# Will this change to a Trainium2 kernel pass its check?

The kernel runs 3 model parts in a row (retnet, hunyuan, clip) on the 8 cores of one Trainium2 chip. It is written with Tile and Bass and kept as a source tree under src/, which a build step joins into one file. The check builds it, runs it in the instruction-level simulator with the race detector on, and compares the outputs with a reference. The source before the change passes.

## The change

~~~diff
--- a/src/common/handover.py
+++ b/src/common/handover.py
@@ -2,9 +2,12 @@
 from src.common.names import BF, CORES, P
 def rows_to_all(block, rows, mine, slot, cols=slice(None), read=None):
     return block.broadcast(rows[:, :, cols], mine[:, cols], slot, read=read)
-def own_rows(block, own, mine, slot, run):
-    tiles, n = mine.shape[1], mine.shape[2]
-    return block.broadcast(own, mine, slot, rearrange="R (S j) t f -> S (t j) R f", sizes={"j": run, "t": tiles, "f": n})
+def own_rows(block, own, tiles, slot, run):
+    def build(me):
+        mine = slice(me.core * run, (me.core + 1) * run)
+        places = [own[t * run:(t + 1) * run, :] for t in range(len(tiles))]
+        return [move(ALL_ENGINES, [([x[mine, 0:own.shape[1]]], [me.dst(at, me.core)]) for x, at in zip(tiles, places)])]
+    block.send(slot, build, ALL_ENGINES, list(tiles), [own], popcount(ALL_ENGINES))
 def rows_to_dies(block, tokens, at, mine, slot, run):
     half = P // 2
     def build(me):
--- a/src/common/memory.py
+++ b/src/common/memory.py
@@ -15,7 +15,7 @@
 place("retnet", 160512, recv=24576, tail=24704)
 place("retnet", "retnet.sends", y=3072)
 place("hunyuan", "retnet.keep", w_o_a=16896, own=4096)
-place("hunyuan", "retnet.w_o", heads=8288, w_ck=2976, memx=4096, gap=512, hT=16896)
+place("hunyuan", "retnet.w_o", heads=8288, w_ck=2976, memx=4096, m2=512, hT=16896)
 place("hunyuan", "retnet.w_o", gathered=16896, part=5632)
 place("hunyuan", "hunyuan.part", w_o_b=14080, spare=1792)
 place("hunyuan", "hunyuan.w_mod01", xn=11264)
@@ -57,11 +57,11 @@
         h.w_mod01 h.w_qkv h.w_cv h.early h.m01 h.vectors""",
     "retnet rows": """
         fixed r.keep r.part r.rows r.small r.y r.w_down r.x1 r.recv r.tail
-        h.m01 h.xn h.w_qkv h.heads h.w_ck h.memx h.w_cv h.hT h.early h.vectors""",
+        h.m01 h.xn h.w_qkv h.heads h.w_ck h.memx h.m2 h.w_cv h.hT h.early h.vectors""",
     "hunyuan heads": """
-        fixed h.hT h.own h.heads h.w_ck h.memx h.m01 h.xn h.x h.w_qkv h.early h.w_mod2 h.w_cv h.kept_a h.kept_b h.vectors""",
+        fixed h.hT h.own h.heads h.w_ck h.memx h.m2 h.m01 h.xn h.x h.w_qkv h.early h.w_mod2 h.w_cv h.kept_a h.kept_b h.vectors""",
     "hunyuan attention": """
-        fixed h.w_o_a h.own h.heads h.w_ck h.memx h.m01 h.w_o_b h.pt h.mix h.w_co_b h.memT h.w_cv h.kept_a h.kept_b h.vectors""",
+        fixed h.w_o_a h.own h.heads h.w_ck h.memx h.m2 h.m01 h.w_o_b h.pt h.mix h.w_co_b h.memT h.w_cv h.kept_a h.kept_b h.vectors""",
     "hunyuan cross": "fixed h.w_o_a h.w_o_b h.w_cq h.w_co_a h.w_co_b h.cross h.second1 h.second2 h.x2tok h.kept_a h.kept_b h.vectors h.gathered",
     "hunyuan up": """
         fixed h.w_up h.gathered h.part h.w_down h.gate h.hid h.recv h.t4 h.xb h.u3 h.second2 h.x2tok h.kept_b h.vectors
--- a/src/hunyuan/config.py
+++ b/src/hunyuan/config.py
@@ -24,7 +24,7 @@
     }
 AREA_OF = {
     "cond": "early", "b01": "early", "bqkv": "early", "sil": "early", "part01": "early",
-    "hrows": "early", "m01": "m01", "mod01": "m01", "own": "own", "memx": "memx", "memT": "memT", "w_ck": "w_ck", "w_cv": "w_cv",
+    "hrows": "early", "m01": "m01", "mod01": "m01", "m2": "m2", "own": "own", "memx": "memx", "memT": "memT", "w_ck": "w_ck", "w_cv": "w_cv",
     "vrows": "vectors", "bckv": "vectors",
     "Kall": "kept_a", "Vall": "kept_a", "mixg": "kept_a", "kc": "kept_a", "vc": "kept_a", "x1T": "kept_a",
     "x1b": "kept_a", "mixT": "kept_a", "qT": "heads", "kT": "heads", "V": "heads", "hT": "hT",
--- a/src/hunyuan/layer.py
+++ b/src/hunyuan/layer.py
@@ -1,9 +1,10 @@
 from src.common.exchange import numbered
-from src.common.names import ACT, BF, rows
+from src.common.handover import own_rows
+from src.common.names import ACT, BF
 from src.common.order import known_at_end, open_gate, run_words
 from src.common.planner import Cost, act, mm
 from src.hunyuan.attn import alloc_attention, alloc_mix, exp_scores, first_max, max_row, score_max, share_mix, weigh_values
-from src.hunyuan.config import D, E, H, HALF, HT, KT, M_TXT, NT, OWN, SL
+from src.hunyuan.config import D, E, H, HALF, HT, KT, M_TXT, NT, OWN, RUN, SL
 from src.hunyuan.cross import (
     add_b_co, alloc_cross, co_part, cq_group, cq_norm, cross_scores, cross_turn, cross_values, text_gain, text_kv,
     text_norm, text_share, text_turn, turn_mix2,
@@ -20,7 +21,7 @@
 from src.hunyuan.vectors import setup_constants, turn_head_vectors, turn_vectors
 STEPS = {
     "t": turn_tiles, "s": ln_stats, "a": ln_apply, "q": qkv_matmul, "n": qkv_norm, "k": qk_turn, "h": turn_head_vectors,
-    "part": lambda L, _: part_mod2(L), "mod": lambda L, i=345: share_mod2(L) if i == 2 else share_mod345(L), "e": first_max,
+    "own": lambda L: own_tokens(L), "part": lambda L, _: part_mod2(L), "mod": lambda L, i=345: share_mod2(L) if i == 2 else share_mod345(L), "e": first_max,
     "E": exp_scores, "V": weigh_values, "M": score_max, "R": max_row, "X": share_mix,
     "w": lambda L, bank, n: L.warm_pe(bank, n), "memT": text_turn,
     "kv": text_kv, "kn": text_norm, "vec": turn_vectors, "f": finish_mod, "base": residual_base, "mix": turn_mix,
@@ -29,16 +30,19 @@
     "cq": cq_group, "bco": add_b_co, "cn": cq_norm, "cs": cross_scores, "cT": cross_turn, "cv": cross_values,
     "load": load_ffn, "sg": split_gate, "mT": turn_mix2, "co": co_part,
 }
+def early_exchanges(L):
+    L.m2 = L.tile("m2", [128, 8, KT])
+    return [L.m2], ["m2", "m2_read"]
 def open_first(L):
-    L.m2 = L.tile("m2", [128, 8, KT])
     L.m345 = L.tile("m345", [128, 8, 3 * KT])
     L.Kall = L.tile("Kall", [128, 8, 2, M_TXT], BF)
     L.Vall = L.tile("Vall", [128, 8, 2, 2, E + 1], BF)
     L.mixg = [L.tile(f"mixg{hf}", [HALF, 8, SL], BF) for hf in range(2)]
-    L.own = L.tile("own", [OWN, 8, 256], BF)
-    L.xown = rows(L.own[:])
-    landing = [L.m2, L.m345, L.Kall, L.Vall, *L.mixg, L.own]
-    L.block = L.exchange.open(landing, ["m2", "m345", "own", "k", "v", "mix0", "mix1"], stream="ffn")
+    L.own = L.tile("own", [OWN, D], BF)
+    landing = [L.m345, L.Kall, L.Vall, *L.mixg, L.own]
+    L.block = L.exchange.open(landing, ["m345", "own", "k", "v", "mix0", "mix1"], reads=1, stream="ffn")
+def own_tokens(L):
+    own_rows(L.block, L.own[:], L.x, "own", RUN)
 def prepare(L):
     alloc_qkv_phase(L)
     setup_constants(L)
--- a/src/hunyuan/mod.py
+++ b/src/hunyuan/mod.py
@@ -57,7 +57,9 @@
     L.part2 = L.tile("part2", [128, KT])
     mod_matvec(L, L.wm2, COLS[0:KT], L.part2[:])
 def share_mod2(L):
-    L.block.broadcast(L.m2[:], L.part2[:], "m2", repeat="R p t -> S p R t")
+    L.rows_block.broadcast(L.m2[:], L.part2[:], "m2", read="m2_read", repeat="R p t -> S p R t")
+def mod2_sent(L):
+    L.rows_block.wait_reads("m2_read", 1, [L.part2])
 def share_mod345(L):
     part = L.tile("part345", [128, 3 * KT])
     mod_matvec(L, L.wm345, COLS, part[:])
--- a/src/hunyuan/oproj.py
+++ b/src/hunyuan/oproj.py
@@ -9,7 +9,7 @@
     nc.vector.tensor_tensor(L.gb[:], L.modT[:, 0:KT], L.vecT[:, L.vcol["b_o"]:L.vcol["b_o"] + KT], ALU.mult)
     for m0, m1 in ((0, 6), (6, KT)):
         tp = L.bank("own", [128, 8, OWN], BF)
-        turn(nc, tp, [L.xown[:, 128 * m:128 * m + 128] for m in range(m0, m1)], L.ident)
+        turn(nc, tp, [L.own[:, 128 * m:128 * m + 128] for m in range(m0, m1)], L.ident)
         nc.vector.tensor_tensor(L.xpT[:, m0:m1, :], tp[:, 0:m1 - m0, :], each(L.gb[:, m0:m1], OWN), ALU.add)
 @scoped
 def turn_mix(L, hf):
--- a/src/hunyuan/plan.py
+++ b/src/hunyuan/plan.py
@@ -1,5 +1,5 @@
 ORDER_HEADS = """
-t01 D s2 a2 q0 Y4 s3 a3 n0 q1 Y5 stores t23 h n1 q2 k0 s4 a4 n2 q3 k1 s5 a5 n3 part2 w35 t45 own mod2 q4 k2 n4 q5 k3 n5
+t01 D s2 a2 q0 Y4 s3 a3 n0 q1 Y5 stores t23 h n1 q2 part2 mod2 k0 s4 a4 n2 q3 k1 s5 a5 n3 w35 t45 open q4 k2 n4 own q5 k3 n5
 e10 w63 k4 w62 k5
 """
 ORDER_ATTENTION = """
--- a/src/retnet/layer.py
+++ b/src/retnet/layer.py
@@ -53,11 +53,11 @@
     slots = [f"x1_{b}" for b in later] + numbered(part=NB) + [SENT] + slots
     L.ffn_block = L.exchange.open(landing, slots, stream="ffn")
     share_mix(L, NB - 1)
-def open_rows(L):
+def open_rows(L, landing, slots):
     L.ys = L.tile("ys", [P, NB, CW], BF)
     for b in range(NB):
         L.rows[b] = L.tile("rows", [P, CORES, CW], BF)
-    L.rows_block = L.exchange.open([*L.rows.values()], numbered(row=NB) + [SENT], stream="rows")
+    L.rows_block = L.exchange.open([*L.rows.values(), *landing], numbered(row=NB) + [SENT] + slots, stream="rows")
 def feed_forward(L, order):
     run_words(L, order, STEPS)
 
--- a/src/schedule.py
+++ b/src/schedule.py
@@ -3,14 +3,14 @@
 from src.hunyuan import layer as hunyuan
 from src.hunyuan import loads as hunyuan_loads
 from src.retnet import layer as retnet
-from src.common.handover import LeftOver, own_rows
+from src.common.handover import LeftOver
 from src.common.names import rows
 from src.common.order import known_at_end
 from src.clip.config import CHUNKS, Layer as Clip
 from src.clip.start import first_norm_rows
 from src.clip.vectors import spread_first_vectors
-from src.hunyuan.config import Layer as Hunyuan, RUN
-from src.hunyuan.mod import finish_mod01, matmuls_mod01, mod01_tiles, natural_log, share_mod01, silu_cond
+from src.hunyuan.config import Layer as Hunyuan
+from src.hunyuan.mod import finish_mod01, matmuls_mod01, mod01_tiles, mod2_sent, natural_log, share_mod01, silu_cond
 from src.hunyuan.qkv import alloc_heads, ln_apply, ln_stats
 from src.retnet.ffn import parts_sent, rows_sent, store_rows
 from src.retnet.plan import FFN_FIRST, FFN_LAST, FFN_SECOND, FFN_THIRD
@@ -36,7 +36,8 @@
     hunyuan_loads.prefetch_qkv(h, [r.x1r[b] for b in (1, 2, 3)])
     silu_cond(h)
     retnet.feed_forward(r, FFN_SECOND)
-    retnet.open_rows(r)
+    retnet.open_rows(r, *hunyuan.early_exchanges(h))
+    h.rows_block = r.rows_block
     alloc_heads(h)
     r.beside = matmuls_mod01(h)
     retnet.feed_forward(r, "X5 D0")
@@ -64,12 +65,12 @@
         hunyuan_loads.load_mod2(h, r.recv[5])
         for b in (3, 4, 5):
             store_rows(r, b)
-    def own(_):
+    def open_first(_):
         parts_sent(r)
+        rows_sent(r)
+        mod2_sent(h)
         hunyuan.open_first(h)
-        own_rows(h.block, h.own[:], r.ys[:], "own", RUN)
-        rows_sent(r)
-    hunyuan.heads(h, {"D": last_product, "Y": last_rows, "stores": last_stores, "own": own})
+    hunyuan.heads(h, {"D": last_product, "Y": last_rows, "stores": last_stores, "open": open_first})
 def hunyuan_to_clip(h, c):
     left = LeftOver(h.program, h.out)
     tokens = clip.token_tiles(c, hunyuan.D)
~~~

## Review

The diff moves m2 out of the hunyuan block into the retnet rows block and rewrites own_rows as a send of L.x slices. Starting from the schedule.py hunks: in what order do open_rows, alloc_heads, last_product, last_rows, last_stores and the hunyuan heads order run?

~~~text
$ cat -n src/schedule.py | sed -n '22,82p'
22	        h = Hunyuan(program, ins["hunyuan"], outs[1])
23	        hunyuan_loads.prefetch(h)
24	        retnet.last_mix(r)
25	        retnet_to_hunyuan(r, h)
26	        hunyuan.attention(h)
27	        hunyuan.output(h)
28	        hunyuan.cross(h)
29	        c = Clip(program, ins["clip"], outs[2])
30	        hunyuan_to_clip(h, c)
31	        program.exchange.close()
32	def retnet_to_hunyuan(r, h):
33	    mod01_tiles(h)
34	    retnet.open_ffn(r, [h.m01], ["m01"])
35	    retnet.feed_forward(r, FFN_FIRST)
36	    hunyuan_loads.prefetch_qkv(h, [r.x1r[b] for b in (1, 2, 3)])
37	    silu_cond(h)
38	    retnet.feed_forward(r, FFN_SECOND)
39	    retnet.open_rows(r)
40	    alloc_heads(h)
41	    r.beside = matmuls_mod01(h)
42	    retnet.feed_forward(r, "X5 D0")
43	    share_mod01(h, r.ffn_block, r.beside)
44	    hunyuan_loads.prefetch_text(h, r.x1r[5])
45	    r.beside = ()
46	    retnet.feed_forward(r, FFN_THIRD)
47	    hunyuan.prepare(h)
48	    h.x = [rows(r.rows[b][:]) for b in sorted(r.rows)]
49	    finish_mod01(h)
50	    h.neghalf = r.neghalf
51	    for tt, (up, down) in enumerate(FFN_LAST):
52	        retnet.feed_forward(r, up)
53	        ln_stats(h, tt)
54	        ln_apply(h, tt)
55	        retnet.feed_forward(r, down)
56	    natural_log(h)
57	    for b in (0, 1, 2):
58	        store_rows(r, b)
59	    def last_product(_):
60	        retnet.feed_forward(r, "D5")
61	    def last_rows(_, b):
62	        retnet.feed_forward(r, f"Y{b}")
63	    def last_stores(_):
64	        hunyuan_loads.load_mod2(h, r.recv[5])
65	        for b in (3, 4, 5):
66	            store_rows(r, b)
67	    def own(_):
68	        parts_sent(r)
69	        hunyuan.open_first(h)
70	        own_rows(h.block, h.own[:], r.ys[:], "own", RUN)
71	        rows_sent(r)
72	    hunyuan.heads(h, {"D": last_product, "Y": last_rows, "stores": last_stores, "own": own})
73	def hunyuan_to_clip(h, c):
74	    left = LeftOver(h.program, h.out)
75	    tokens = clip.token_tiles(c, hunyuan.D)
76	    def open_last():
77	        landing, slots = clip.early_exchanges(c)
78	        landing += [*c.tokens.values(), left.rows]
79	        hunyuan.open_last(h, landing, [f"rows{t}" for t in tokens] + slots + [left.slot])
80	        c.first_block = h.block
81	    hunyuan.second_norm(h, open_last)
82	    left.mine = [o[:] for o in h.o]
~~~

Lines 39-72 show open_rows before alloc_heads, share_mod01 on r.ffn_block, and store_rows of 0 to 2 before the heads order; the waits themselves lie in other files. The diff of memory.py turns gap into m2, 512 bytes. What are the areas, their owners and the phase lists around h.m2?

~~~text
$ cat -n src/common/memory.py | sed -n '1,80p'
1	END = 212832
2	AREAS = {"fixed": (0, 512)}
3	def place(layer, on, **sizes):
4	    at = AREAS[on][0] if isinstance(on, str) else on
5	    for name, size in sizes.items():
6	        AREAS[name if "." in name else f"{layer}.{name}"] = at, size
7	        at += size
8	place("retnet", 512, keep=20960)
9	place("retnet", 21504, w_o=16384, w_up=16384, landing=49152, small=2112, sends=5728, xts=24672, proj=56320, cycle=8192, attn=12288)
10	place("retnet", "retnet.landing", own_rows=1344, ga8=704, xown=22528, xr=16384, cs=3072, gap=3072, zero=1024, squares=1024)
11	place("retnet", "retnet.landing", part=24576, rows=24576)
12	place("retnet", "retnet.xts", xT=12288, xall=12384)
13	place("retnet", "retnet.xts", w_down=12288)
14	place("retnet", "retnet.proj", **{"hunyuan.w_mod01": 11264}, x1=4096)
15	place("retnet", 160512, recv=24576, tail=24704)
16	place("retnet", "retnet.sends", y=3072)
17	place("hunyuan", "retnet.keep", w_o_a=16896, own=4096)
18	place("hunyuan", "retnet.w_o", heads=8288, w_ck=2976, memx=4096, gap=512, hT=16896)
19	place("hunyuan", "retnet.w_o", gathered=16896, part=5632)
20	place("hunyuan", "hunyuan.part", w_o_b=14080, spare=1792)
21	place("hunyuan", "hunyuan.w_mod01", xn=11264)
22	place("hunyuan", "retnet.rows", x=24576)
23	place("hunyuan", "retnet.xall", w_qkv=11616)
24	place("hunyuan", "retnet.small", work=24640, middle=16896, text=13824, kept_a=32800, kept_b=18464, vectors=2784)
25	place("hunyuan", "hunyuan.work", lead=8288, pt=13824, mix=2112)
26	place("hunyuan", "retnet.w_down", w_mod2=8288)
27	place("hunyuan", "hunyuan.work", cross=24640)
28	place("hunyuan", "hunyuan.work", t4=2816, gap_t4=4352, xb=10688, u3=4608)
29	place("hunyuan", "hunyuan.text", memT=4096, gap_x1=2240, w_cv=3392, early=1920, m01=1024)
30	place("hunyuan", "hunyuan.text", second1=5184, second2=5888, gap_tok=640, x2tok=2112)
31	place("hunyuan", "retnet.landing", w_cq=30976, w_co_a=16896)
32	place("hunyuan", "hunyuan.middle", w_co_b=14080)
33	place("hunyuan", "hunyuan.w_o_a", w_up=16896)
34	place("hunyuan", "hunyuan.middle", w_mod345=16896)
35	place("hunyuan", "hunyuan.w_cq", w_down=16896, gate=5632, hid=9216, recv=16896)
36	place("hunyuan", "hunyuan.gate", part_b=5632)
37	place("hunyuan", 8192, part_c=5632, gsl2=704)
38	place("clip", "hunyuan.own", tokens_a=2816, **{"hunyuan.o_a": 1280})
39	place("clip", "hunyuan.recv", xn=5120)
40	place("clip", "hunyuan.w_up", late=15744, **{"hunyuan.o_b": 1152})
41	place("clip", "hunyuan.gathered", h0=6400, hid=6400, x=3200)
42	place("clip", "hunyuan.part", hm=6400, mix=2048, own=5120, temp=512)
43	place("clip", "hunyuan.spare", cols=1792)
44	place("clip", "hunyuan.w_down", w_up=25600, w_down=25600, gap_t4=768, smask=10240, probs=11008, other=7680)
45	place("clip", 135168, w_o_first=7680, pt=4096, recv=9600)
46	place("clip", "clip.recv", xn_a=2560)
47	place("clip", "clip.w_o_first", y=7680)
48	place("clip", "clip.tokens_a", ln=2816)
49	place("clip", "hunyuan.kept_a", w_qkv=20480, masks=2560, rows=960, tokens_bc=7680, yall=15360, ha=6400)
50	place("clip", "clip.tokens_bc", w_o=7680)
51	STAGES = {
52	    "retnet start": """
53	        fixed r.keep r.w_o r.w_up r.own_rows r.ga8 r.xown r.xr r.cs r.gap r.zero r.squares r.xT r.xall r.proj r.cycle r.attn""",
54	    "retnet attention": "fixed r.keep r.w_o r.w_up r.landing r.small r.sends r.w_down r.xall r.proj r.cycle r.attn",
55	    "retnet ffn": """
56	        fixed r.keep r.w_o r.w_up r.landing r.small r.sends r.w_down r.x1 r.recv r.tail
57	        h.w_mod01 h.w_qkv h.w_cv h.early h.m01 h.vectors""",
58	    "retnet rows": """
59	        fixed r.keep r.part r.rows r.small r.y r.w_down r.x1 r.recv r.tail
60	        h.m01 h.xn h.w_qkv h.heads h.w_ck h.memx h.w_cv h.hT h.early h.vectors""",
61	    "hunyuan heads": """
62	        fixed h.hT h.own h.heads h.w_ck h.memx h.m01 h.xn h.x h.w_qkv h.early h.w_mod2 h.w_cv h.kept_a h.kept_b h.vectors""",
63	    "hunyuan attention": """
64	        fixed h.w_o_a h.own h.heads h.w_ck h.memx h.m01 h.w_o_b h.pt h.mix h.w_co_b h.memT h.w_cv h.kept_a h.kept_b h.vectors""",
65	    "hunyuan cross": "fixed h.w_o_a h.w_o_b h.w_cq h.w_co_a h.w_co_b h.cross h.second1 h.second2 h.x2tok h.kept_a h.kept_b h.vectors h.gathered",
66	    "hunyuan up": """
67	        fixed h.w_up h.gathered h.part h.w_down h.gate h.hid h.recv h.t4 h.xb h.u3 h.second2 h.x2tok h.kept_b h.vectors
68	        h.o_a c.xn_a
69	        c.tokens_a c.w_qkv c.masks c.rows c.tokens_bc c.cols c.other c.w_o_first""",
70	    "hunyuan down": """
71	        fixed h.part_c h.gsl2 h.o_a h.o_b h.part h.w_down h.part_b h.hid h.recv h.t4 h.x2tok h.kept_b h.vectors
72	        c.h0 c.hid c.x c.mix c.own c.temp c.smask c.probs c.pt c.xn_a
73	        c.tokens_a c.w_qkv c.masks c.rows c.tokens_bc c.cols c.other c.w_o_first""",
74	    "clip start": """
75	        fixed h.o_a h.o_b c.xn c.tokens_a c.h0 c.hid c.x c.hm c.mix c.own c.cols c.other c.w_o_first c.w_qkv c.masks c.rows
76	        c.tokens_bc c.yall c.ha""",
77	    "clip": """
78	        fixed h.o_a h.o_b c.late c.ln c.h0 c.hid c.x c.hm c.mix c.own c.cols c.w_up c.w_down c.other c.smask c.pt c.probs
79	        c.y c.recv c.temp c.w_qkv c.masks c.rows c.w_o c.yall c.ha""",
80	}
~~~

By lines 9 and 18 h.m2 takes bytes 36864 to 37376 (21504 plus 8288, 2976 and 4096), inside retnet.w_o, which spans 21504 to 37888. Line 56 still lists r.w_o in the retnet ffn stage. What does the rest of the file check of a stage, and does it order a new tile behind old holders of its bytes?

~~~text
$ cat -n src/common/memory.py | sed -n '80,150p'
80	}
81	def check(stage, names):
82	    full = {"r": "retnet", "h": "hunyuan", "c": "clip"}
83	    spans = [(*AREAS[".".join(full.get(part, part) for part in name.split("."))], name) for name in names.split()]
84	    spans.sort()
85	    for (at, size, name), (start, _, other) in zip(spans, [*spans[1:], (END, 0, "the end")]):
86	        assert at % 32 == 0 and at + size <= start, (stage, name, other)
87	for item in STAGES.items():
88	    check(*item)
89	BANKS = {
90	    "retnet": {
91	        "v_ps": "076000", "g_ps": "543226", "qk_ps": "212613", "st_ps": "27175724", "mix_ps": "045341", "mixT_ps": "534660",
92	        "o_ps": "175767", "x1_ps": "532323", "u_ps": "454545", "hidT_ps": "111113", "d_ps": "0270" + 4 * "0267" + "6734",
93	        "sum_ps": "7",
94	    },
95	    "hunyuan": {
96	        "cond": "5", "mod": "653", "heads": "7", "tp": "012", "qk": "34", "vv": "56", "tq": "7", "first_max": "012345012015",
97	        "s": "01", "st": "24", "row": "7", "pv": "6", "memT": "01", "kv": "45", "kT": "6", "vectors": "6",
98	        "own": "12", "mixT": "3", "acc": "012", "cq": "01", "css": "2", "cs": "34730147", "ctp": "5", "cpv": "6", "m2T": "2",
99	        "co": "017", "mean": "3", "gate": "56", "var": "4", "bup": "7", "up": "012345", "x2": "67", "dn": "012345",
100	    },
101	    "clip": {"t": "120", "mm": "345", "s": "67"},
102	}
~~~

The place lines of memory.py put h.m2 over the place of retnet.w_o, while the diff opens it with the rows block and waits on m2_read. Which lines of the tree make, send or wait on these blocks, and which read m2, own, xown, part2 or RUN?

~~~text
$ grep -rnE '\bm2\b|xown\b|\.own\b|part2\b|rows_block|wait_reads|def (send|broadcast|open|wait|close|rows_sent|parts_sent|store_rows|tile|known_at_end|heads|run_words)\b|ALL_ENGINES|popcount|\bRUN\b' src
src/retnet/config.py:30:    "own_rows": "own_rows", "ga8": "ga8", "xown": "xown", "xr": "xr", "cos_rows": "cs", "sin_rows": "cs", "gap": "gap",
src/retnet/startup.py:33:        totals = L.xown[:, LATER_W - 2 * LATER:].bitcast(F32)
src/retnet/startup.py:65:        cells = [(L.own[:, (k // NJ) * CW + k % NJ:(k // NJ + 1) * CW:NJ], L.ident[0:1, 0:1]) for k in range(n)]
src/retnet/startup.py:66:        cells.append((L.ones[0:1, :], L.own[:, 2 * CW:2 * CW + 1]))
src/retnet/startup.py:71:        out, gain = L.xown[:, piece(b)].bitcast(BF).rearrange("p (j t) -> p j t", t=P), each(L.cols[:, 0:NJ], P)
src/retnet/startup.py:105:            ("moved", at["own"], [L.cols]), ("moved", at["own", NB - 1], [L.xown]), ("moved", at["rope", 1], L.turn),
src/retnet/startup.py:107:            ("filled", len(rooms.jobs), [L.ident, L.ones, L.zero, L.ga8, L.own, *L.cs]),
src/retnet/layer.py:32:    L.sent_xt = block.broadcast(L.xall[:], L.xown[:], "xT")
src/retnet/layer.py:60:    L.rows_block = L.exchange.open([*L.rows.values()], numbered(row=NB) + [SENT], stream="rows")
src/retnet/ffn.py:25:def parts_sent(L):
src/retnet/ffn.py:26:    L.ffn_block.wait_reads(SENT, NB, L.part.values())
src/retnet/ffn.py:41:    rows_to_all(L.rows_block, L.rows[b], L.ys[:, b, :], f"row{b}", read=SENT)
src/retnet/ffn.py:42:def rows_sent(L):
src/retnet/ffn.py:43:    L.rows_block.wait_reads(SENT, NB, [L.ys])
src/retnet/ffn.py:44:def store_rows(L, b):
src/retnet/loads.py:17:    L.own = L.tile("own_rows", [1, 2 * CW + 2], BF)
src/retnet/loads.py:23:    L.xown = L.tile("xown", [P, LATER_W], U16)
src/retnet/loads.py:39:            "gm": lambda: (L.own[:, CW:n], ins["g_m"][:].unsqueeze(0)),
src/retnet/loads.py:40:            "ld": lambda: (L.own[:, n:n + 1], ins["log_decay"][:].unsqueeze(0)),
src/retnet/loads.py:49:        (L.own[:, 0:CW], L.ins["g_a"][mine].unsqueeze(0)),
src/hunyuan/cross.py:112:    m2 = L.mix2[:].rearrange("p h e -> p (h e)")
src/hunyuan/cross.py:114:    turn(nc, tp, [m2[:, 128 * m:128 * m + 128] for m in range(m0, m1)], L.ident)
src/hunyuan/config.py:14:RUN = 16
src/hunyuan/layer.py:33:    L.m2 = L.tile("m2", [128, 8, KT])
src/hunyuan/layer.py:38:    L.own = L.tile("own", [OWN, 8, 256], BF)
src/hunyuan/layer.py:39:    L.xown = rows(L.own[:])
src/hunyuan/layer.py:40:    landing = [L.m2, L.m345, L.Kall, L.Vall, *L.mixg, L.own]
src/hunyuan/layer.py:41:    L.block = L.exchange.open(landing, ["m2", "m345", "own", "k", "v", "mix0", "mix1"], stream="ffn")
src/hunyuan/layer.py:45:def heads(L, more):
src/hunyuan/attn.py:5:from src.hunyuan.config import E, NT, RUN, SL, T
src/hunyuan/attn.py:49:                      rearrange="R (S j) t f -> S (t j) R f", sizes={"j": RUN, "t": 3})
src/hunyuan/plan.py:2:t01 D s2 a2 q0 Y4 s3 a3 n0 q1 Y5 stores t23 h n1 q2 k0 s4 a4 n2 q3 k1 s5 a5 n3 part2 w35 t45 own mod2 q4 k2 n4 q5 k3 n5
src/hunyuan/mod.py:57:    L.part2 = L.tile("part2", [128, KT])
src/hunyuan/mod.py:58:    mod_matvec(L, L.wm2, COLS[0:KT], L.part2[:])
src/hunyuan/mod.py:60:    L.block.broadcast(L.m2[:], L.part2[:], "m2", repeat="R p t -> S p R t")
src/hunyuan/mod.py:66:    every = L.m2[:] if i == 2 else L.m345[:, :, (i - 3) * KT:(i - 3 + n) * KT]
src/hunyuan/ffn.py:7:from src.hunyuan.config import D, HALF, HT, KT, NT, OWN, RUN, SL
src/hunyuan/ffn.py:107:def parts_sent(L, half):
src/hunyuan/ffn.py:109:    L.block.wait_reads(f"sent{half}", n, [L.part[tt] for tt in range(half * n, half * n + n)])
src/hunyuan/ffn.py:132:        rows_to_dies(L.block, *tokens, L.o[tt][:], f"rows{tt}", RUN)
(96 lines in all)
~~~

Memory.py lines 81 to 88 check listed spans only; they name no waits. The grep printed 40 of 96 lines and showed SENT waits in retnet/ffn.py 25 to 43 and m2 read at mod.py 66. The layer.py hunk imports from src.common.exchange: how do open, send, broadcast and wait_reads there assign semaphores and order the landings?

~~~text
$ cat -n src/common/exchange.py | sed -n '1,80p'
1	from contextlib import ExitStack
2	from src.common.arms import ARMS, Me, popcount
3	from src.common.names import CHIP, CORES, ENG
4	def numbered(**counts):
5	    return [f"{name}{i}" for name, n in counts.items() for i in range(n)]
6	class Exchange:
7	    RING = 44
8	    def __init__(self, tc):
9	        self.tc, self.block, self.unsettled = tc, None, []
10	    def open_first(self, landing, slot):
11	        return self.open(landing, numbered(unused=self.RING - 1) + [slot])
12	    def open(self, landing, slots, reads=0, settle=True, **how):
13	        self.close(settle)
14	        stack = ExitStack()
15	        assert len(slots) + reads <= self.RING, "the ring is too small"
16	        landing = [t[:] for t in landing]
17	        cc = stack.enter_context(self.tc.collective(replica_groups=CHIP, shared_outs=landing, sems=len(slots) + reads, **how))
18	        self.block = Block(self.tc, cc, stack, slots)
19	        return self.block
20	    def close(self, settle=True):
21	        if self.block is not None:
22	            self.unsettled.append(self.block)
23	            if settle:
24	                self.settle()
25	            self.block.stack.close()
26	            self.block = None
27	    def settle(self):
28	        for block in self.unsettled:
29	            block.settle(0)
30	        self.unsettled = []
31	class Block:
32	    def __init__(self, tc, cc, stack, slots):
33	        self.tc, self.cc, self.stack = tc, cc, stack
34	        self.slot = dict(zip(slots, cc.sems))
35	        self.reads = list(cc.sems[len(slots):])
36	        self.reading = []
37	    def broadcast(self, dst, src, slot, read=None, **pattern):
38	        cc, pattern = self.cc, pattern or {"repeat": "R p f -> S p R f"}
39	        local = None if read is None else self.slot[read]
40	        inc = cc.remote_dma_broadcast_einops(dst, src, remote_sem=self.slot[slot], local_sem=local, **pattern)
41	        cc.wait_inc(self.slot[slot], inc, acquire=[dst])
42	        return cc.last_trigger
43	    def wait_reads(self, slot, count, sources):
44	        inc = count * self.tc.nc.gpsimd.remote_dma_broadcast_local_sem_inc
45	        self.cc.wait_inc(self.slot[slot], inc, acquire_for_writing=[t[:] for t in sources], block_collective=True)
46	    def send(self, slot, build, mask, sources, landing, increments, receivers=range(CORES)):
47	        self.settle(len(self.reads) - 1)
48	        arrived, read = self.slot[slot], self.reads[0]
49	        self.reads.append(self.reads.pop(0))
50	        for arm in self.tc.SwitchCoreId([ENG.Pool], n=ARMS):
51	            me = Me(arm, arrived)
52	            self.cc.remote_dma_fused(build(me), local_sem=read)
53	            if len(receivers) < CORES and me.core in receivers:
54	                self.cc.wait_inc(arrived, increments, acquire=landing)
55	        self.reading.append((slot, read, popcount(mask), sources))
56	        if len(receivers) == CORES:
57	            self.cc.wait_inc(arrived, increments, acquire=landing)
58	    def settle(self, left):
59	        while len(self.reading) > left:
60	            _, read, count, sources = self.reading.pop(0)
61	            self.cc.wait_inc(read, count, acquire_for_writing=sources, block_collective=True)
62	    def release(self, slot):
63	        while any(pending[0] == slot for pending in self.reading):
64	            self.settle(len(self.reading) - 1)
~~~

Exchange.py shows that send ties its read of the sources to a wait placed in a later settle, while broadcast with read gives the wait to wait_reads. The plan.py hunk moves the product behind part2 earlier. Which PSUM bank, weight tile and inputs do mod_matvec and share_mod2 use, and who reads m2 at line 66?

~~~text
$ cat -n src/hunyuan/mod.py | sed -n '14,84p'
14	    nc.vector.memset(t[:], 0.0)
15	    nc.scalar.activation(t[:, 0:1], c[:, 0:1], ACT.Tanh, scale=0.5)
16	    nc.scalar.activation(t[0:48, 1:2], c[0:48, 1:2], ACT.Tanh, scale=0.5)
17	    nc.vector.tensor_scalar(t[:], t[:], 0.5, 0.5, ALU.mult, ALU.add)
18	    nc.vector.tensor_tensor(t[:, 0:1], t[:, 0:1], c[:, 0:1], ALU.mult)
19	    nc.vector.tensor_tensor(t[0:48, 1:2], t[0:48, 1:2], c[0:48, 1:2], ALU.mult)
20	    split(nc, L.sil, t[:])
21	def natural_log(L):
22	    L.nc.scalar.preload_act_table_set("natural_log_exp_and_others")
23	def mod_matmuls(L, pieces, cols, part, at_once=None):
24	    nc, n = L.nc, len(cols)
25	    ps = L.bank("mod", [128, len(pieces) * n, 2])
26	    for k, rows in ((0, 128), (1, 48)):
27	        slots = [(ps[:, i * n + j, :], w[k][:, c], L.sil[0:rows, k, :], i + j + k == 0, k == 1)
28	                 for i, w in enumerate(pieces) for j, c in enumerate(cols)]
29	        step = at_once if at_once and k == 0 else len(slots)
30	        for at in range(0, len(slots), step):
31	            accumulate(nc, slots[at:at + step])
32	            if step < len(slots):
33	                yield
34	    nc.vector.tensor_reduce(part, ps[:], AX.X, ALU.add)
35	@scoped
36	def mod_matvec(L, pieces, cols, part):
37	    for _ in mod_matmuls(L, pieces, cols, part):
38	        pass
39	def mod_finish(L, every, dst, bias):
40	    nc = L.nc
41	    nc.vector.tensor_reduce(dst, every.rearrange("p r t -> p t r"), AX.X, ALU.add)
42	    nc.vector.tensor_tensor(dst, dst, bias, ALU.add)
43	def mod01_tiles(L):
44	    L.m01 = L.tile("m01", [128, 8, 2 * KT])
45	    L.part01 = L.tile("part01", [128, 2 * KT])
46	    L.mod01 = L.tile("mod01", [128, 2 * KT])
47	def matmuls_mod01(L):
48	    return mod_matmuls(L, L.wm01, [slice(t, D, KT) for t in range(KT)], L.part01[:], at_once=2)
49	def share_mod01(L, block, matmuls):
50	    for _ in matmuls:
51	        pass
52	    block.broadcast(L.m01[:], L.part01[:], "m01", repeat="R p t -> S p R t")
53	def finish_mod01(L):
54	    mod_finish(L, L.m01[:], L.mod01[:], L.b01[:].rearrange("p i t -> p (i t)"))
55	    L.nc.vector.tensor_scalar(L.mod01[:, KT:], L.mod01[:, KT:], 1.0, None, ALU.add)
56	def part_mod2(L):
57	    L.part2 = L.tile("part2", [128, KT])
58	    mod_matvec(L, L.wm2, COLS[0:KT], L.part2[:])
59	def share_mod2(L):
60	    L.block.broadcast(L.m2[:], L.part2[:], "m2", repeat="R p t -> S p R t")
61	def share_mod345(L):
62	    part = L.tile("part345", [128, 3 * KT])
63	    mod_matvec(L, L.wm345, COLS, part[:])
64	    L.block.broadcast(L.m345[:], part[:], "m345", repeat="R p t -> S p R t")
65	def finish_mod(L, i, n):
66	    every = L.m2[:] if i == 2 else L.m345[:, :, (i - 3) * KT:(i - 3 + n) * KT]
67	    at = slice((i - 2) * KT, (i - 2 + n) * KT)
68	    mod_finish(L, every, L.modT[:, at], L.vecT[:, at])
~~~

Mod.py line 25 takes a bank named mod, which memory.py line 96 maps to 6, 5 and 3, so the second product, part2, likely takes bank 5. Line 96 also gives vv banks 5 and 6. The STEPS line of layer.py names qkv_matmul and qkv_norm: when are the qk and vv banks of q2 taken, and does q2 or only n2 read them last?

~~~text
$ cat -n src/hunyuan/qkv.py | sed -n '12,84p'
12	    if tt == NT - 1:
13	        rsqrt_ln(nc, st[:, 26:27], st[:, 25:26], 1.0, L.eps)
14	    else:
15	        nc.vector.tensor_scalar(st[:, 25:26], st[:, 25:26], EPS, None, ALU.add)
16	        rsqrt_pow(nc, st[:, 26:27], st[:, 25:26], L.neghalf[:])
17	@scoped
18	def ln_apply(L, tt):
19	    st = L.st[tt]
20	    L.xn[tt] = L.scratch("xh", [128, D], BF)
21	    L.nc.vector.tensor_scalar(L.xn[tt][:], L.x[tt][:, 0:D], st[:, 24:25], st[:, 26:27], ALU.subtract, ALU.mult)
22	@scoped
23	def turn_tiles(L, *tts):
24	    nc = L.nc
25	    xhs, t0, n = [L.xn[tt] for tt in tts], tts[0], len(tts)
26	    for g, act in ((0, False), (4, True), (8, False)):
27	        k = min(4, KT - g)
28	        tp = L.bank("tp", [128, 1024], BF)
29	        tpv = tp[:, 0:4 * 128 * n].rearrange("p (k c) -> p k c", c=128 * n)
30	        for kk in range(k):
31	            turn(nc, tpv[:, kk, :].rearrange("p (i c) -> p i c", i=n), [xh[:, g + kk::KT] for xh in xhs], L.ident)
32	        for kk in range(k):
33	            kt = g + kk
34	            dst = L.hT[:, kt, 128 * t0:128 * (t0 + n)]
35	            sc, sh = L.mod01[:, KT + kt:KT + kt + 1], L.mod01[:, kt:kt + 1]
36	            if act:
37	                nc.scalar.activation(dst, tpv[:, kk, :], ACT.Identity, bias=sh, scale=sc)
38	            else:
39	                nc.vector.tensor_scalar(dst, tpv[:, kk, :], sc, sh, ALU.mult, ALU.add)
40	@scoped
41	def qkv_matmul(L, tt):
42	    nc = L.nc
43	    qk, vv = L.bank("qk", [128, 2, SL]), L.bank("vv", [128, SL])
44	    for kt in range(KT):
45	        lhs = L.hT[:, kt, 128 * tt:128 * tt + 128]
46	        for i in range(2):
47	            accumulate(nc, [(qk[:, i, :], lhs, L.wqkv[i].row(kt), i == 0 and kt == 0, kt == KT - 1)])
48	        product(nc, vv[:], [(lhs, L.wqkv[2].row(kt))], opens=kt == 0, closes=kt == KT - 1)
49	    L.acc[tt] = qk, vv
50	@scoped
51	def qkv_norm(L, tt):
52	    nc = L.nc
53	    qk, vv = L.acc[tt]
54	    z = L.scratch("z", [128, 4, E])
55	    bias = L.bqkv[:].rearrange("p (a e) -> p a e", e=E)
56	    nc.vector.tensor_tensor(z[:], qk[:].rearrange("p a (h e) -> p (a h) e", e=E), bias[:, 0:4, :], ALU.add)
57	    nc.vector.tensor_tensor(L.V[:, tt, :, 0:E], vv[:].rearrange("p (a e) -> p a e", e=E), bias[:, 4:6, :], ALU.add)
58	    last = tt == NT - 1
59	    L.qn[tt] = rms_heads(L, z[:], L.scratch("zn", [128, 4, E], BF)[:], nc.vector if last else None, (lambda: first_max(L, 0, 0)) if last else None)
60	@scoped
61	def qk_turn(L, tt):
62	    nc, qn = L.nc, L.qn[tt]
63	    tq = L.bank("tq", [128, 4, 128], BF)
64	    turn(nc, tq, [qn[:, i, :] for i in range(4)], L.ident)
65	    cols = slice(128 * tt, 128 * tt + 128)
66	    nc.scalar.copy(L.qT[0:E, :, cols], tq[0:E, 0:2, :])
67	    nc.scalar.activation(L.kT[0:E, :, cols], tq[0:E, 2:4, :], ACT.Copy, scale=L.gk[:, 0:1])
68	def rms_heads(L, z, zn, engine=None, meanwhile=None):
69	    nc = L.nc
70	    rows, n = z.shape[0], z.shape[1]
71	    ss = L.scratch("ss", [128, 4])[0:rows, 0:n]
72	    for i in range(n):
73	        sq = L.scratch("sq", [128, E], BF)[0:rows, :]
74	        nc.scalar.activation(sq, z[:, i, :], ACT.Square, accum_out=ss[:, i:i + 1])
75	    rsqrt_ln(nc, ss, ss, 1.0 / E, L.eps)
76	    if meanwhile is not None:
77	        meanwhile()
78	    (engine or nc.gpsimd).tensor_tensor(zn, z, each(ss, E), ALU.mult)
79	    return zn
80	def alloc_heads(L):
81	    nc = L.nc
82	    L.qT = L.tile("qT", [128, 2, T], BF)
83	    L.kT = L.tile("kT", [128, 2, T], BF)
84	    L.V = L.tile("V", [128, NT, 2, E + 1], BF)
~~~

Qkv.py line 43 takes vv in q2 and line 57 reads it in n2, so in the new order part2 takes its bank while the vv of q2 still awaits n2. Where are bank, scoped and the cycling of the BANKS strings defined, and which places take mod or vv banks?

~~~text
$ grep -rnE 'def (bank|scoped|tile|scratch|known_at_end|run_words|open_gate|tracked|released?)\b|BANKS|bank\("(mod|vv|cond)"|\.acc\b|mod_matvec\(|release' src
src/hunyuan/mod.py:9:    c = L.bank("cond", [128, 2])
src/hunyuan/mod.py:25:    ps = L.bank("mod", [128, len(pieces) * n, 2])
src/hunyuan/mod.py:36:def mod_matvec(L, pieces, cols, part):
src/hunyuan/mod.py:58:    mod_matvec(L, L.wm2, COLS[0:KT], L.part2[:])
src/hunyuan/mod.py:63:    mod_matvec(L, L.wm345, COLS, part[:])
src/hunyuan/qkv.py:43:    qk, vv = L.bank("qk", [128, 2, SL]), L.bank("vv", [128, SL])
src/hunyuan/qkv.py:49:    L.acc[tt] = qk, vv
src/hunyuan/qkv.py:53:    qk, vv = L.acc[tt]
src/hunyuan/qkv.py:91:    L.st, L.xn, L.acc, L.qn, L.kn, L.kz = {}, {}, {}, {}, {}, {}
src/common/arena.py:1:from src.common.memory import AREAS, BANKS, END
src/common/arena.py:18:    def bank(self, name, shape, dtype, b):
src/common/arena.py:23:        self.arena, self.plan = arena, BANKS[layer]
src/common/arena.py:53:    def tile(self, name, shape, dtype, at=None):
src/common/order.py:9:def known_at_end(nc, tiles):
src/common/order.py:11:def open_gate(gate, tile, engine):
src/common/order.py:13:def run_words(layer, order, steps):
src/common/order.py:22:def scoped(fn):
src/common/memory.py:89:BANKS = {
src/common/exchange.py:62:    def release(self, slot):
src/common/program.py:41:    def tile(self, name, shape, dtype=F32):
src/common/program.py:47:    def scratch(self, name, shape, dtype=F32):
src/clip/norm.py:43:    k.block.release(slot("h", ch))
src/clip/project.py:72:            kv_block(k, l - 1).release(slot("k", ch, l - 1))
src/clip/project.py:98:            kv_block(k, l - 1).release(slot("v", ch, l - 1))
src/clip/project.py:113:    k.block.release(slot("part", ch))
~~~

The grep pointed to bank and tile in src/common/arena.py 18 to 53 and showed mod banks taken at mod.py 25 alone, vv banks at qkv.py 43. How does arena.py pick the n-th bank of a tag, and what happens when the bank still holds a tile that has a later reader?

~~~text
$ cat -n src/common/arena.py | sed -n '1,75p'
1	from src.common.memory import AREAS, BANKS, END
2	from src.common.names import F32
3	BANK = 2048
4	def size_of(shape, dtype):
5	    size = 4 if dtype == F32 else 2
6	    for n in shape[1:]:
7	        size *= n
8	    return -(-size // 32) * 32
9	class Arena:
10	    def __init__(self, tc, stack):
11	        self.sbuf = stack.enter_context(tc.sbuf_pool(name="arena", bufs=1))
12	        self.psum = stack.enter_context(tc.psum_pool(name="banks", bufs=1))
13	        self.serial = 0
14	    def at(self, name, shape, dtype, offset):
15	        assert offset + size_of(shape, dtype) <= END, name
16	        self.serial += 1
17	        return self.sbuf.tile(shape, dtype, name=f"{name}_{self.serial}", offset=offset)
18	    def bank(self, name, shape, dtype, b):
19	        self.serial += 1
20	        return self.psum.tile(shape, dtype, name=f"{name}_{self.serial}", offset=BANK * b)
21	class Banks:
22	    def __init__(self, arena, layer):
23	        self.arena, self.plan = arena, BANKS[layer]
24	        self.taken = dict.fromkeys(self.plan, 0)
25	    def __call__(self, name, shape, dtype=F32):
26	        k, self.taken[name] = self.taken[name], self.taken[name] + 1
27	        return self.arena.bank(name, shape, dtype, int(self.plan[name][k % len(self.plan[name])]))
28	class GivenBanks(Banks):
29	    given = ()
30	    def __call__(self, name, shape, dtype=F32):
31	        b, *self.given = self.given
32	        assert str(b) in self.plan[name], name
33	        return self.arena.bank(name, shape, dtype, b)
34	class Ring:
35	    def __init__(self, arena, name, first, size, n, shape, dtype):
36	        self.arena, self.name, self.first, self.size, self.n = arena, name, first, size, n
37	        self.shape, self.dtype, self.turn = shape, dtype, 0
38	    def next(self, shape=None, dtype=None):
39	        shape, dtype = shape or self.shape, dtype or self.dtype
40	        assert size_of(shape, dtype) <= self.size, self.name
41	        k, self.turn = self.turn, (self.turn + 1) % self.n
42	        return self.arena.at(self.name, shape, dtype, self.first + k * self.size)
43	class Area:
44	    def __init__(self, arena, name):
45	        self.arena, self.name = arena, name
46	        self.start, self.size = AREAS[name]
47	        self.used, self.rings = 0, {}
48	    def take(self, name, size, at=None):
49	        if at is None:
50	            at, self.used = self.used, self.used + size
51	        assert at + size <= self.size, (self.name, name, at, size, self.size)
52	        return self.start + at
53	    def tile(self, name, shape, dtype, at=None):
54	        return self.arena.at(name, shape, dtype, self.take(name, size_of(shape, dtype), at))
55	    def ring(self, name, shape, dtype, n, at=None, room=None):
56	        size = room or size_of(shape, dtype)
57	        return Ring(self.arena, name, self.take(name, n * size, at), size, n, shape, dtype)
58	    def turn(self, name, shape, dtype, n=2, room=None):
59	        if name not in self.rings:
60	            self.rings[name] = self.ring(name, shape, dtype, n, room=room)
61	        return self.rings[name].next(shape, dtype)
~~~

Arena.py lines 18 to 27 put each bank at a fixed offset and count takings per tag, so the second mod bank is 5 and the third vv bank, that of q2, is 5 too. Nothing there checks for later readers. What do the pages on Tile say of a new tile over a live one, and of the order on an engine?

~~~text
$ grep -rnE 'overlap|deadlock|released|program order|stale|reorder|acquire_for_writing' docs
(library or docs, not printed)
~~~

Line 167 of docs/SKILL.md names, among others, tiles placed by offset and manual scheduling. The pages say the vector engine's queue is strictly first in, first out. In the library, what is said of a tile at an offset whose bytes a live tile with a later reader still holds?

~~~text
$ grep -rnE '(overlap|same bytes|covers|shares).*(releas|live|still|tile)|(releas|live|still).*(overlap|same bytes)|[Uu]se.after.(free|release)|after (it|its).*(was|is) (released|freed)|(released|freed) tile|tile.*(deadlock|never be released)|deadlock.*(tile|slot|pool)' lib/concourse
(library or docs, not printed)
~~~

The grep pointed to lib/concourse/tile_autobufs.py 3614, an error text for live tiles placed on overlapping addresses, and to tile_scheduler.py 119 to 149 on deadlock. For part2 at bank 5 over the vv of q2, does the placement code raise there, or merely add a wait on the release?

~~~text
$ cat -n lib/concourse/tile_autobufs.py | sed -n '3560,3634p'
(library or docs, not printed)
~~~

The lines read in tile_autobufs.py hold an assertion that no tile is placed on bytes a live tile occupies, calling the contrary a backward edge that can close a cycle; whether that sweep covers tiles at given offsets, those lines did not show. The bank clash follows from printed lines; the form of the failure is likely. How does the check on the changed kernel end?

## Verdict

1. The change sends m2 through the retnet rows block, builds own by a send from L.x, and moves part2 from after n3 to between q2 and k0, ahead of n2.
2. PSUM banks: arena.py 25-27 count takings per tag. "mod" is "653" (memory.py 96): mod01 takes 6 (schedule.py 41, mod.py 25), part2 takes 5. "vv" is "56": q0, q1, q2 take 5, 6, 5. qkv.py 43 takes q2's vv, and line 57 reads it only in n2.
3. Before, n2 stood ahead of part2, so bank 5 had been read. Now part2's matmuls need bank 5 while q2's vv awaits n2. On the vector engine, part2's tensor_reduce (mod.py 34) stands before n2's tensor_tensor (qkv.py 57). The matmuls wait for n2, n2 for the reduce, and the reduce for the matmuls: a cycle, if the scheduler keeps program order, which is likely. This risk weighs most.
4. SBUF: m2 fills bytes 36864-37376, inside retnet.w_o; the last reader of w_o was not read. This stays open.
5. Exchange: the read of part2 has its own slot, m2_read, on which wait_reads waits, and reads=1 serves send (exchange.py 43-57). When that read of L.x settles against later loads over retnet.rows was not read. This stays open.
6. The build may instead raise the live-overlap assertion (tile_autobufs.py 3613), or give a bad read. The cycle is the likelier end.

Forecast: deadlock.

## The check

~~~text
tile_stack_retnet_hunyuan_clip_b.py: 50 modules, 3105 lines
E   concourse.bass_interp.DeadlockException: Deadlock detected!
E   Tile mod_389_2536 (needed by I-2537, InstMatmult from src/common/matmul.py:11) is waiting for a slot of tag 'offset=10240 bytes=2048 bufs=1 align_bytes=32' of pool 'banks' (bufs=1); all of that tag's slots are held by vv_387_2500.
E   Tile w_o_456_3155 (needed by I-3169, InstDMACopy from src/common/stream.py:67) is waiting for a slot of tag 'offset=512 bytes=5632 bufs=1 align_bytes=32' of pool 'arena' (bufs=1); live tiles on the bytes of that tag's free slots: neghalf_6_113.
E   If the tiles on a line above must be live at the same time, raise bufs= for their tag or give some of them another tag.
E   If tiles on the same bytes must be live at the same time, give one of them other bytes, for example with offset= or a larger ring window.
Core 0 deadlocked waiting for tile slot mod_389_2536 (space=PSUM, bytes=262144, tag=Some("offset=10240 bytes=2048 bufs=1 align_bytes=32_banks_98")) in I-2537
Core 0 deadlocked waiting for tile slot w_o_456_3155 (space=SB, bytes=720896, tag=Some("offset=512 bytes=5632 bufs=1 align_bytes=32_arena_95")) in I-3169
(cores stuck: [0]; every core's waits and its program are in check.log)
1 failed
~~~

## Finding the cause

The check ends as forecast: a scheduler deadlock in which mod_389 needs bank 5 (offset 10240) held by vv_387, while w_o_456 waits for neghalf. Which steps stand around part2 in the order strings of the changed src/hunyuan/plan.py, so that a free bank can be chosen?

~~~text
$ cat -n src/hunyuan/plan.py | sed -n '1,40p'
1	ORDER_HEADS = """
2	t01 D s2 a2 q0 Y4 s3 a3 n0 q1 Y5 stores t23 h n1 q2 part2 mod2 k0 s4 a4 n2 q3 k1 s5 a5 n3 w35 t45 open q4 k2 n4 own q5 k3 n5
3	e10 w63 k4 w62 k5
4	"""
5	ORDER_ATTENTION = """
6	e01 w64 R0 e11 E00 R1 M200 E01 M210 M201 E02 M211 M202 E10 M212 V00 R2 M300 E11 V01 M310 M301
7	E12 M311 V02 M302 E20 M312 V10 R3 E21 V11 E22 V12 X0 E30 V20 E31 V21 E32 memT V22 V30 V31 V32 X1
8	"""
9	ORDER_OUTPUT = "kv0 kn0 kv1 kn1 w73 mod w72 gain w73 share vec f21 base mix0 w76 mix1 gate o0 o1 o2"
10	ORDER_CROSS = """
11	cq0 bco cq1 cn0 cq2 cn1 cs0 cq3 cn2 cs1 cT0 load cs2 w22 cv0 cn3 cT1 cs3 w32 cv1 cT2 w22 mT0 cv2 cT3
12	co0 f33 sg cv3 mT1 co1 mT2 w41 co2
13	"""
~~~

The deadlock's second line names neghalf, which w_o_456 must replace at offset 512. Where does the source read neghalf and rsqrt_pow, and do those readers stand behind part2 on the stuck order rather than being a separate fault?

~~~text
$ grep -rnE 'neghalf|rsqrt_pow' src
src/retnet/tables.py:2:from src.common.norm import mean_square, rsqrt_pow
src/retnet/tables.py:8:    L.neghalf = L.tile("neghalf", [P, 1])
src/retnet/tables.py:9:    nc.gpsimd.memset(L.neghalf[:], -0.5)
src/retnet/tables.py:31:    rsqrt_pow(nc, L.rs[:, cols], L.mse[:, cols], L.neghalf[:])
src/retnet/attn.py:3:from src.common.norm import row_moments, rsqrt_pow
src/retnet/attn.py:29:    rsqrt_pow(nc, rstd[:], ve[:], L.neghalf[:])
src/retnet/out.py:3:from src.common.norm import mean_square, rsqrt_pow
src/retnet/out.py:33:    rsqrt_pow(nc, L.rs2[b][:], mse[:], L.neghalf[:])
src/hunyuan/qkv.py:3:from src.common.norm import row_moments, rsqrt_ln, rsqrt_pow
src/hunyuan/qkv.py:16:        rsqrt_pow(nc, st[:, 26:27], st[:, 25:26], L.neghalf[:])
src/schedule.py:51:    h.neghalf = r.neghalf
src/common/norm.py:14:def rsqrt_pow(nc, out, in_, neghalf):
src/common/norm.py:15:    nc.gpsimd.tensor_tensor(out=out, in0=in_, in1=neghalf.to_broadcast(list(in_.shape)), op=ALU.pow)
src/clip/norm.py:4:from src.common.norm import centred, feature_sum, mean_square, rsqrt_pow
src/clip/norm.py:37:    rsqrt_pow(nc, var[:, 1:2], var[:, 0:1], k.t["neghalf"][0:no])
src/clip/start.py:4:from src.common.norm import row_moments, rsqrt_pow
src/clip/start.py:14:    nc.gpsimd.memset(k.tile("neghalf", [P, 1])[:], -0.5)
src/clip/start.py:37:    rsqrt_pow(nc, rstd, var, k.t["neghalf"][0:n, :])
~~~

Bank 5 is held by the vv of q2 when part2 asks for it. Which places in src/hunyuan take banks, and under which tags, so that the holder of bank 6 at part2 can be told?

~~~text
$ grep -rnE 'bank\(' src/hunyuan
src/hunyuan/cross.py:13:        tp = L.bank("memT", [128, 4, 256], BF)
src/hunyuan/cross.py:20:    kv = L.bank("kv", [128, 2, SL])
src/hunyuan/cross.py:35:    tq = L.bank("kT", [128, 2, 2, 128], BF)
src/hunyuan/cross.py:55:    acc = L.bank("cq", [128, 4, OWN])
src/hunyuan/cross.py:73:    ss = L.bank("css", [OWN, 4])
src/hunyuan/cross.py:83:        s = L.bank("cs", [OWN, 2, M_TXT])
src/hunyuan/cross.py:97:    tp = L.bank("ctp", [128, 8, OWN], BF)
src/hunyuan/cross.py:104:    pv = L.bank("cpv", [OWN, 4, E + 1])
src/hunyuan/cross.py:113:    tp = L.bank("m2T", [128, 8, OWN], BF)
src/hunyuan/cross.py:120:        L.co = [L.bank("co", [128, 4, OWN]) for _ in range(3)]
src/hunyuan/config.py:48:        warm(self.nc, self.arena.bank("warm", [128, 512], F32, bank)[:], self.wide[:, 0:128], self.wide[:], n)
src/hunyuan/layer.py:128:            down_columns(L, tt, columns, bank("mm", [128, 512]))
src/hunyuan/layer.py:135:        finish_tile(L, tt, tokens, bank("t", [128, SL]))
src/hunyuan/attn.py:14:    s = L.bank(bank, [128, 512])[:, 0:keys.stop - keys.start]
src/hunyuan/attn.py:24:    row = L.bank("row", [128, 384])
src/hunyuan/attn.py:35:    st = L.bank("st", [128, 2, 512])
src/hunyuan/attn.py:43:        u["pv"] = L.bank("pv", [128, 3, E + 1])
src/hunyuan/vectors.py:15:    ps = L.bank("heads", [128, 1, 32], BF)
src/hunyuan/vectors.py:25:    ps = L.bank("vectors", [128, 1, 96], BF)
src/hunyuan/mod.py:9:    c = L.bank("cond", [128, 2])
src/hunyuan/mod.py:25:    ps = L.bank("mod", [128, len(pieces) * n, 2])
src/hunyuan/ffn.py:12:    mean = L.bank("mean", [128, OWN])
src/hunyuan/ffn.py:21:    var = L.bank("var", [128, OWN])
src/hunyuan/ffn.py:33:    bps = L.bank("bup", [128, HT, 2])
src/hunyuan/ffn.py:48:    ps = L.bank("gate", [128, 4, 128])
src/hunyuan/ffn.py:66:        tp = L.bank("x2", [128, 8, 128], BF)
src/hunyuan/ffn.py:80:    ups = [L.bank("up", [128, 8, HALF]) for _ in range(HT)]
src/hunyuan/ffn.py:89:    up = L.bank("up", [128, 8, HALF])
src/hunyuan/ffn.py:105:        down_columns(L, tt, columns, L.bank("dn", [128, 512]))
src/hunyuan/qkv.py:28:        tp = L.bank("tp", [128, 1024], BF)
src/hunyuan/qkv.py:43:    qk, vv = L.bank("qk", [128, 2, SL]), L.bank("vv", [128, SL])
src/hunyuan/qkv.py:63:    tq = L.bank("tq", [128, 4, 128], BF)
src/hunyuan/oproj.py:11:        tp = L.bank("own", [128, 8, OWN], BF)
src/hunyuan/oproj.py:17:    tp = L.bank("mixT", [128, KT, HALF], BF)
src/hunyuan/oproj.py:29:    acc = L.bank("acc", [128, 4, OWN])
~~~

The grep for neghalf shows qkv.py line 16 reading it in ln_stats for tiles before the last; the plan puts s4 behind part2, so that wait is likely a consequence. Plan line 2 puts n1 before q2 and part2, and q3 after n2, so bank 6 is between owners there. Does bank 6 for part2 clear the cycle?

The scheduler says that mod_389 needs PSUM offset 10240, bank 5, held by vv_387. The mod banks are "653" at memory.py line 96: mod01 takes 6, part2 takes 5. The vv banks are "56", so q2, the third taker, also has 5. Its last reader is n2 (qkv.py line 57). The change in plan.py line 2 put part2 between q2 and n2; before, part2 followed n3. The matmuls of part2 wait for n2, while n2 stands on the vector engine behind the tensor_reduce of part2 (mod.py line 34). The wait of w_o_456 for neghalf likely follows, since s4 is stuck behind part2. Bank 6, taken by q1, is given back by n1 before q2, and q3 takes it only after n2, so part2 fits there.

~~~diff
--- a/src/common/memory.py
+++ b/src/common/memory.py
@@ -93,7 +93,7 @@
         "sum_ps": "7",
     },
     "hunyuan": {
-        "cond": "5", "mod": "653", "heads": "7", "tp": "012", "qk": "34", "vv": "56", "tq": "7", "first_max": "012345012015",
+        "cond": "5", "mod": "663", "heads": "7", "tp": "012", "qk": "34", "vv": "56", "tq": "7", "first_max": "012345012015",
         "s": "01", "st": "24", "row": "7", "pv": "6", "memT": "01", "kv": "45", "kT": "6", "vectors": "6",
         "own": "12", "mixT": "3", "acc": "012", "cq": "01", "css": "2", "cs": "34730147", "ctp": "5", "cpv": "6", "m2T": "2",
         "co": "017", "mean": "3", "gate": "56", "var": "4", "bup": "7", "up": "012345", "x2": "67", "dn": "012345",
~~~

The deadlock on bank 5 should disappear, as part2 takes bank 6 after n1 has read the vv of q1 and hands it to q3 after its tensor_reduce. The check likely passes; the reads of L.x by the own send and the place of m2 were not followed to the end and remain the doubt.

~~~text
tile_stack_retnet_hunyuan_clip_b.py: 50 modules, 3105 lines
E   concourse.bass_interp.DeadlockException: Deadlock detected!
E   Tile w_cq_466_3165 (needed by I-3176, InstDMACopy from src/common/stream.py:67) is waiting for a slot of tag 'offset=76800 bytes=5632 bufs=1 align_bytes=32' of pool 'arena' (bufs=1); live tiles on the bytes of that tag's free slots: rows_259_1802.
E   If tiles on the same bytes must be live at the same time, give one of them other bytes, for example with offset= or a larger ring window.
Core 0 deadlocked waiting for tile slot w_cq_466_3165 (space=SB, bytes=720896, tag=Some("offset=76800 bytes=5632 bufs=1 align_bytes=32_arena_95")) in I-3176
(cores stuck: [0]; every core's waits and its program are in check.log)
1 failed
~~~

The bank 5 cycle is gone; now w_cq_466 at byte 76800 waits for rows_259, a retnet rows tile that own_rows reads through send. Exchange.py puts the wait for such a read in a later settle. In src/hunyuan/layer.py, what comes after own_tokens, and where does the next send or open stand?

~~~text
$ cat -n src/hunyuan/layer.py | sed -n '20,98p'
20	from src.hunyuan.qkv import alloc_qkv_phase, ln_apply, ln_stats, qk_turn, qkv_matmul, qkv_norm, turn_tiles
21	from src.hunyuan.vectors import setup_constants, turn_head_vectors, turn_vectors
22	STEPS = {
23	    "t": turn_tiles, "s": ln_stats, "a": ln_apply, "q": qkv_matmul, "n": qkv_norm, "k": qk_turn, "h": turn_head_vectors,
24	    "own": lambda L: own_tokens(L), "part": lambda L, _: part_mod2(L), "mod": lambda L, i=345: share_mod2(L) if i == 2 else share_mod345(L), "e": first_max,
25	    "E": exp_scores, "V": weigh_values, "M": score_max, "R": max_row, "X": share_mix,
26	    "w": lambda L, bank, n: L.warm_pe(bank, n), "memT": text_turn,
27	    "kv": text_kv, "kn": text_norm, "vec": turn_vectors, "f": finish_mod, "base": residual_base, "mix": turn_mix,
28	    "gain": text_gain, "share": text_share, "gate": lambda L: open_gate(L.gate_co, L.Vall[:], L.nc.gpsimd),
29	    "o": lambda L, i: o_group(L, 4 * i),
30	    "cq": cq_group, "bco": add_b_co, "cn": cq_norm, "cs": cross_scores, "cT": cross_turn, "cv": cross_values,
31	    "load": load_ffn, "sg": split_gate, "mT": turn_mix2, "co": co_part,
32	}
33	def early_exchanges(L):
34	    L.m2 = L.tile("m2", [128, 8, KT])
35	    return [L.m2], ["m2", "m2_read"]
36	def open_first(L):
37	    L.m345 = L.tile("m345", [128, 8, 3 * KT])
38	    L.Kall = L.tile("Kall", [128, 8, 2, M_TXT], BF)
39	    L.Vall = L.tile("Vall", [128, 8, 2, 2, E + 1], BF)
40	    L.mixg = [L.tile(f"mixg{hf}", [HALF, 8, SL], BF) for hf in range(2)]
41	    L.own = L.tile("own", [OWN, D], BF)
42	    landing = [L.m345, L.Kall, L.Vall, *L.mixg, L.own]
43	    L.block = L.exchange.open(landing, ["m345", "own", "k", "v", "mix0", "mix1"], reads=1, stream="ffn")
44	def own_tokens(L):
45	    own_rows(L.block, L.own[:], L.x, "own", RUN)
46	def prepare(L):
47	    alloc_qkv_phase(L)
48	    setup_constants(L)
49	def heads(L, more):
50	    alloc_attention(L)
51	    run_words(L, ORDER_HEADS, STEPS | more)
52	def attention(L):
53	    nc = L.nc
54	    L.kc = L.tile("kc", [128, 2, M_TXT], BF)
55	    L.vc = L.tile("vc", [128, 2, 2, E + 1], BF)
56	    nc.gpsimd.memset(L.vc[:, :, :, E:E + 1], 1.0)
57	    nc.gpsimd.memset(L.kc[64:128, :, :], 0.0)
58	    alloc_mix(L)
59	    load_attention(L)
60	    with nc.named_scope("self_attention"):
61	        run_words(L, ORDER_ATTENTION, STEPS)
62	def output(L):
63	    load_cross(L)
64	    L.nc.scalar.preload_act_table_set("natural_log_exp_and_others")
65	    L.xpT = L.tile("xpT", [128, KT, OWN])
66	    L.x1T = L.tile("x1T", [128, KT, OWN])
67	    L.x1b = L.tile("x1b", [128, KT, OWN], BF)
68	    L.mixT = L.tile("mixT", [128, KT, OWN], BF)
69	    run_words(L, ORDER_OUTPUT, STEPS)
70	def open_second(L):
71	    L.rstd = L.tile("rstd", [128, OWN])
72	    L.qc = L.tile("qc", [E, H, OWN], BF)
73	    L.cT = L.tile("cT", [128, 2, KT, HALF], BF)
74	    L.x2rows = L.tile("x2rows", [OWN, D], BF)
75	    L.rall = L.tile("rall", [128, 8, OWN])
76	    L.x2tok = L.tile("x2tok", [128, NT, SL], BF)
77	    L.cAll = [L.tile("cAll", [128, 8, KT, HALF], BF) for _ in range(2)]
78	    L.block = L.exchange.open([*L.cAll, L.rall, L.x2tok], numbered(c=3) + ["rall", "x2"])
79	def cross(L):
80	    open_second(L)
81	    L.x2T = L.xpT
82	    alloc_cross(L)
83	    run_words(L, ORDER_CROSS, STEPS)
84	def second_norm(L, open_next):
85	    centre(L)
86	    for i, (k0, k1) in enumerate(((0, 3), (3, KT))):
87	        L.block.broadcast(L.cAll[0][:, :, k0:k1, :], L.cT[:, 0, k0:k1, :], f"c{i}", repeat="R p m t -> S p R m t")
88	    for g in (0, 4, 8):
89	        gate_rows(L, g)
90	    deviation(L)
91	    L.block.broadcast(L.rall[:], L.rstd[:], "rall", repeat="R p t -> S p R t")
92	    L.block.broadcast(L.cAll[1][:], L.cT[:, 1, :, :], "c2", repeat="R p m t -> S p R m t")
93	    load_down(L)
94	    L.second = L.block
95	    open_next()
96	    L.nc.scalar.preload_act_table(ACT.Gelu_apprx_tanh)
97	    alloc_ffn(L)
98	    L.warm_pe(6, 4)
~~~

The stuck tile is w_cq, wanted by a copy from src/common/stream.py. Where in src are w_cq and its sibling weights asked for, and where does settle, release or a send on a block occur in the hunyuan part?

~~~text
$ grep -rnE 'w_cq|w_co_a|\.settle\(|\.send\(|\.release\(|settle=' src
src/hunyuan/config.py:42:PLACED = "w_o_a w_o_b w_mod01 w_mod2 w_mod345 w_qkv w_cq w_co_a w_co_b w_up w_down o_a o_b"
src/hunyuan/loads.py:68:    L.wcq = square(L, "w_cq", *6 * (L.areas["w_cq"],))
src/hunyuan/loads.py:71:    L.stream.later(chunks[:3] + L.wcq.loads("w_cq") + mod + chunks[3:])
src/hunyuan/loads.py:74:    L.wco = square(L, "w_co", *3 * (L.areas["w_co_a"],), *3 * (L.areas["w_co_b"],))
src/common/handover.py:10:    block.send(slot, build, ALL_ENGINES, list(tiles), [own], popcount(ALL_ENGINES))
src/common/handover.py:23:    block.send(slot, build, ALL_ENGINES, [mine], [landing], increments)
src/common/handover.py:29:    block.send(slot, build, CROSS_DIE, sources, landing, CORES * popcount(CROSS_DIE), receivers=[0])
src/common/memory.py:31:place("hunyuan", "retnet.landing", w_cq=30976, w_co_a=16896)
src/common/memory.py:35:place("hunyuan", "hunyuan.w_cq", w_down=16896, gate=5632, hid=9216, recv=16896)
src/common/memory.py:65:    "hunyuan cross": "fixed h.w_o_a h.w_o_b h.w_cq h.w_co_a h.w_co_b h.cross h.second1 h.second2 h.x2tok h.kept_a h.kept_b h.vectors h.gathered",
src/common/exchange.py:12:    def open(self, landing, slots, reads=0, settle=True, **how):
src/common/exchange.py:20:    def close(self, settle=True):
src/common/exchange.py:24:                self.settle()
src/common/exchange.py:29:            block.settle(0)
src/common/exchange.py:47:        self.settle(len(self.reads) - 1)
src/common/exchange.py:64:            self.settle(len(self.reading) - 1)
src/common/arms.py:33:    block.send(slot, build, ALL_ENGINES, [tile[:]], [tile[:]], popcount(ALL_ENGINES) * (DIE - 1))
src/common/arms.py:38:    block.send(slot, build, ALL_ENGINES, [src[:]], [dst[:]], popcount(ALL_ENGINES) * (DIE - 1))
src/common/arms.py:42:    block.send(slot, build, CROSS_DIE, [a for a, _ in moves], landing, popcount(CROSS_DIE))
src/clip/sends.py:14:    k.block = k.exchange.open(landing, slots, reads=3, settle=False, alternate_barrier_sems=True)
src/clip/norm.py:43:    k.block.release(slot("h", ch))
src/clip/layer.py:84:        left.send(k.first_block, t)
src/clip/project.py:72:            kv_block(k, l - 1).release(slot("k", ch, l - 1))
src/clip/project.py:98:            kv_block(k, l - 1).release(slot("v", ch, l - 1))
src/clip/project.py:113:    k.block.release(slot("part", ch))
~~~

What do the docstrings in the library say of block_collective and acquire_for_writing, and of which engine such a wait takes?

~~~text
$ grep -rnE 'block_collective|acquire_for_writing' lib/concourse/tile.py
(library or docs, not printed)
~~~

Layer.py shows no wait on the own read after own_tokens: the next is the settle in the open of open_second, line 78, after attention and output. The loads grep pointed to src/hunyuan/loads.py 68 to 74. Where does that file start the w_cq loads, and what follows them on the stream?

~~~text
$ cat -n src/hunyuan/loads.py | sed -n '40,84p'
40	    known_at_end(L.nc, [*(t for pieces in L.wm01 for t in pieces), L.cond, L.b01, L.bqkv, L.hrows])
41	    for w, arrived in zip(L.wqkv, arrivals):
42	        L.stream.later(w.loads("w_qkv"), seen=arrived)
43	def prefetch_text(L, arrived):
44	    L.memx = L.tile("memx", [128, 2, D_TXT], BF)
45	    L.wckv = [L.tile(n, [128, 8, SL], BF) for n in ("w_ck", "w_cv")]
46	    moves = [(w[:], L.ins[n].rearrange("(p t) n -> p t n", t=8)) for w, n in zip(L.wckv, ("w_ck", "w_cv"))]
47	    moves.append((L.memx[:], L.ins["mem"].rearrange("(t p) n -> p t n", p=128)))
48	    L.stream.later([Load("text", moves), *late_vectors(L, "vectors")], seen=arrived)
49	def late_vectors(L, key):
50	    ins = L.ins
51	    L.vrows = L.tile("vrows", [83, 128], BF)
52	    at, L.vcol, rows = 0, {}, []
53	    for name, lo in (("b_mod", 2 * D), ("b_o", 0), ("b_co", 0), ("b_down", 0), ("b_up", 0)):
54	        n = ins[name].shape[0] // 128 - lo // 128
55	        rows.append(as_rows(L.vrows, at, ins[name][lo:lo + 128 * n]))
56	        L.vcol[name] = at
57	        at += n
58	    L.bckv = L.tile("bckv", [128, 2 * SL], BF)
59	    spread = [on_every(L.bckv[:, i * SL:(i + 1) * SL], ins[n]) for i, n in enumerate(("b_ck", "b_cv"))]
60	    return [Load(key, rows, [L.vrows[:]]), Load(key, spread, [L.bckv[:]])]
61	def load_mod2(L, seen):
62	    L.wm2, plan = plan_wmod(L, "mod2_", 22 * 128, 11 * 128, L.areas["w_mod2"])
63	    L.stream.later(plan, seen=seen)
64	def square(L, name, *areas, inner=1):
65	    return Tiled(L.ins[name], standing(name, *areas), per=2, inner=inner)
66	def load_attention(L):
67	    L.wo = square(L, "w_o", *3 * (L.areas["w_o_a"],), *3 * (L.areas["w_o_b"],), inner=KT)
68	    L.wcq = square(L, "w_cq", *6 * (L.areas["w_cq"],))
69	    L.wm345, mod = plan_wmod(L, "mod345_", 33 * 128, 33 * 128, L.areas["w_mod345"])
70	    chunks = L.wo.loads("w_o")
71	    L.stream.later(chunks[:3] + L.wcq.loads("w_cq") + mod + chunks[3:])
72	def load_cross(L):
73	    L.gate_co = L.stream.gate()
74	    L.wco = square(L, "w_co", *3 * (L.areas["w_co_a"],), *3 * (L.areas["w_co_b"],))
75	    L.stream.load("second", [Gate(L.gate_co), *L.wco.loads("w_co")])
76	def load_ffn(L):
77	    L.wup = Tiled(L.ins["w_up"], standing("w_up", *4 * (L.areas["w_up"],)), per=3)
78	    L.wdn = Tiled(L.ins["w_down"], standing("w_down", *3 * (L.areas["w_down"],)), per=2)
79	    L.stream.later(L.wup.loads("w_up") + L.wdn.loads("w_down")[:2], seen=L.Vall)
80	def load_down(L):
81	    L.stream.later(L.wdn.loads("w_down")[2:], seen=L.cAll[0])
~~~

The library grep pointed to lib/concourse/tile.py 716 to 806 for wait_inc. What does an executed wait with block_collective hold and release?

~~~text
$ cat -n lib/concourse/tile.py | sed -n '728,806p'
(library or docs, not printed)
~~~

The steps of the order strings run through run_words in src/common/order.py, and the stuck copies through the stream. How does order.py run words?

~~~text
$ cat -n src/common/order.py | sed -n '1,40p'
1	from concourse import mybir
2	def after(tc, later, earlier, reason):
3	    info = mybir.DependencyInfo(mybir.DependencyClass.Sync, mybir.DependencyReason.DATA)
4	    tc.add_manual_dep(later.ins, earlier.ins.name, info, reason=reason)
5	def beside(tc, later, earlier, reason):
6	    tc.declare_no_dep(later.ins, earlier.ins, reason=reason)
7	def seen_by(engine, tiles):
8	    return engine.keepalive_nop([engine.lower_ap(t[:]) for t in tiles])
9	def known_at_end(nc, tiles):
10	    seen_by(nc.sync, tiles)
11	def open_gate(gate, tile, engine):
12	    engine.keepalive_nop([engine.lower_ap(tile)]).then_inc(gate, 1)
13	def run_words(layer, order, steps):
14	    for word in order.split():
15	        name = word.rstrip("0123456789")
16	        steps[name](layer, *map(int, word[len(name):]))
17	def chain(*steps):
18	    def all_of_them(layer, *at):
19	        for step in steps:
20	            step(layer, *at)
21	    return all_of_them
22	def scoped(fn):
23	    def run(layer, *args, **kw):
24	        tag = fn.__name__ + "_".join(str(a) for a in args if isinstance(a, (int, str)))
25	        with layer.nc.named_scope(tag):
26	            return fn(layer, *args, **kw)
27	    return run
~~~

Loads.py lines 66 to 71 put the w_cq loads, then mod345 and the rest of w_o, on the stream in load_attention; order.py line 16 runs words in sequence. By tile.py, this core's later writes of the buffers in acquire_for_writing= wait for the announced count, and block_collective=True makes the wait execute on Pool. Does a release of own at the end of heads free the rows tiles in time?

The scheduler says that w_cq_466, at byte 76800, waits for rows_259. The change's own_rows sends from L.x, the retnet rows tiles, and exchange.py lines 47 to 57 leave the wait for that read to a later settle. With reads=1 (layer.py line 43) and the sends of handover.py elsewhere, the next settle of this block is in the open of open_second, layer.py line 78. load_attention asks for w_cq before that (loads.py line 71), over those bytes, and queues mod345 and the rest of w_o behind it. The attention and output steps, likely needing these weights, come before the settle in the program, so the load waits for the settle and the settle for the load. Before, own_rows read ys, not the rows tiles. Block.release, exchange.py lines 62 to 64, can settle own ahead of load_attention.

~~~diff
--- a/src/hunyuan/layer.py
+++ b/src/hunyuan/layer.py
@@ -49,6 +49,7 @@
 def heads(L, more):
     alloc_attention(L)
     run_words(L, ORDER_HEADS, STEPS | more)
+    L.block.release("own")
 def attention(L):
     nc = L.nc
     L.kc = L.tile("kc", [128, 2, M_TXT], BF)
~~~

The wait for the own read now comes before the w_cq loads, so the rows tiles should be given up and the build should get past w_cq. The check likely passes; among the parts still unread is how the copied rows of own reach their landing and their counts.

~~~text
tile_stack_retnet_hunyuan_clip_b.py: 50 modules, 3106 lines
Relative error of output 0 in the simulator: 4.580e-03
Relative error of output 1 in the simulator: 5.367e-03
Relative error of output 2 in the simulator: 6.751e-03
1 passed
~~~

The fix was run again with one part left out at a time (lines of the changed kernel):
- src/common/memory.py:96: needed; without it: E   concourse.bass_interp.DeadlockException: Deadlock detected!
- src/hunyuan/layer.py:52: needed; without it: E   concourse.bass_interp.DeadlockException: Deadlock detected!

## Why

The change deadlocks the build twice. In plan.py it puts part2 between q2 and n2, while memory.py line 96 gives bank 5 to part2 and to q2's vv, which n2 reads: the first run names mod_389 waiting for vv_387. With bank 6 for part2, the next run names w_cq_466 waiting for rows_259: own_rows sends from L.x, and the wait for that read came only in open_second, after load_attention. Releasing own after the heads order passed; leaving out either edit deadlocked.

The first try left the read of L.x unfollowed; its wait, behind load_attention, kept rows_259 live.

In these runs the build deadlocked where an older tile's read, or the wait for it, came after a newer tile on its bytes and itself stood behind work that waited for that newer tile; with neither left so, the check passed.

Read before the verdict: src/schedule.py:22-82, src/common/memory.py:1-80, src/common/memory.py:80-150, src/common/exchange.py:1-80, src/hunyuan/mod.py:14-84, src/hunyuan/qkv.py:12-84, src/common/arena.py:1-75, lib/concourse/tile_autobufs.py:3560-3634.
